# Will this change to a Trainium2 kernel pass its check?

The kernel runs 3 model parts in a row (pythia410, gru, glmedge) on the 8 cores of one Trainium2 chip. It is written with Tile and Bass and kept as a source tree under src/, which a build step joins into one file. The check builds it, runs it in the instruction-level simulator with the race detector on, and compares the outputs with a reference. The source before the change passes.

## The change

~~~diff
--- a/src/pythia410/ln.py
+++ b/src/pythia410/ln.py
@@ -33,7 +33,7 @@
 def warm(L, k, ring):
     bank = ring.take(L.pe)
     L.pe.wait(k.ready)
-    for _ in range(16):
+    for _ in range(12):
         ins = L.pe.eng.matmul(bank.f32(4, P), k.ident[:], k.ones[:].unsqueeze(1).to_broadcast([P, 4, P]), start=True, stop=True)
     bank.free = (L.pe.mark(ins),)
 def send(m, X, c, *after):
--- a/src/schedule.py
+++ b/src/schedule.py
@@ -127,10 +127,10 @@
     e_loads.out_weights(e, S, w.ei, p.xT_done[4])
     yield 0.0
 ORDER = (
-    "NLPFPLPLOP NTFFTFFFFF FFLFFFFFFB BBBBBBBFBB OBLFFFOFFB FFFBBBBBBB BBFFFBBBFB KBBBTBLFBF CBFFFBBBFB BBBBMFGFBG "
-    "KGGGCTFFFF FCFFFLLLKB GBRBGFBBBF BGGLBBBBBG RBBGBFRFFB BFBBRBFGBB LBFFBKRLCG FFRRFCFFFB FGFBBRFGBG BLBRBBGBFF "
-    "BBGBFBBGRB FFFLBBBBBR FBRBFBRBEG GRFECECFRE FFEEFFERFF GERFBGGFGG BCBRBRRBKB RBBBKGBREE GBE",
-    "RBRRBBEBBE BBBBRBBBRB BBBEBERECE ECRR",
+    "NPLLFLOPPP TFFFNFFFTF FFFFFFFFBB BBBBBBBBFB FFFFFFBBFB BFBFBBBBFB FBFBFLBOBT BCFBBBLBFF BFFFLBBBBB BCBFGFBFFF "
+    "FBGBFGGGTF FFBBCFRMBB BKFBGFGBBL BFRBBBBKCR GBFGFGFBBG RFBGBFLFLB BFBFLBBFFR FGRRBKBBOG FLKBCBRFBB BRBBBLGBLF "
+    "FBGGBFGGRB FBFFBBBBRB RRBEBFGRFE FBFLECFCRG EEFGEKRFGF EKFFFGRCEB FGGBBBRBBR RBBRBBBBBB GEBBRBEGE",
+    "RBRREBBEBE BRBERBBBBB RECCEERR",
 )
 def parts(w):
     chains = dict(P=prepares(w), N=norm(w.L, w.p, w.k, w.ring, w.X, 1), F=fronts(w), B=backs(w), C=close(w), T=late_sends(w), O=others(w), G=gru_steps(w), R=gru_rows(w),
~~~

## Review

The diff cuts the warm matmuls from 16 to 12 and rewrites both ORDER strings. Which files make up src/, so that the consumers of ORDER can be found?

~~~text
$ wc -l src/*
    1 src/NAME
  206 src/build.py
   23 src/common/arena.py
   32 src/common/banks.py
   14 src/common/consts.py
   24 src/common/exchange.py
    6 src/common/fold.py
   21 src/common/lanes.py
    8 src/common/names.py
   25 src/common/norms.py
    7 src/common/pe.py
   29 src/common/point.py
   12 src/common/sections.py
   18 src/common/stream.py
   26 src/common/vectors.py
    7 src/common/weave.py
   72 src/glmedge/attend.py
    7 src/glmedge/config.py
   19 src/glmedge/loads.py
   28 src/glmedge/output.py
   23 src/glmedge/plan.py
   40 src/glmedge/prepare.py
   50 src/glmedge/project.py
    7 src/gru/config.py
   15 src/gru/loads.py
   79 src/gru/mlp.py
   18 src/gru/plan.py
   33 src/gru/prepare.py
   40 src/gru/steps.py
   79 src/main.py
   87 src/pythia410/attend.py
   12 src/pythia410/config.py
   22 src/pythia410/down.py
   46 src/pythia410/ln.py
   22 src/pythia410/loads.py
   28 src/pythia410/plan.py
   51 src/pythia410/prepare.py
   32 src/pythia410/qkv.py
   12 src/pythia410/rope.py
   34 src/pythia410/total.py
   34 src/pythia410/up.py
  142 src/schedule.py
 1491 total
~~~

The diff rewrites both strings of ORDER in src/schedule.py. What do the generators behind the letters in schedule.py do?

~~~text
$ cat -n src/schedule.py | sed -n '1,80p'
1	from src.common.weave import play, run
2	from src.glmedge import attend as e_attend
3	from src.glmedge import loads as e_loads
4	from src.glmedge import prepare as e_prepare
5	from src.glmedge import project as e_project
6	from src.glmedge.output import output
7	from src.gru import loads as g_loads
8	from src.gru import mlp as g_mlp
9	from src.gru import prepare as g_prepare
10	from src.gru import steps
11	from src.gru.config import GROUPS
12	from src.pythia410 import attend, loads, prepare
13	from src.pythia410.down import down
14	from src.pythia410.ln import norm, send, spread, warm
15	from src.pythia410.qkv import qkv
16	from src.pythia410.total import total
17	from src.pythia410.up import up
18	def begin(w):
19	    L, S, Q, k, p, ring = w.L, w.S, w.Q, w.k, w.p, w.ring
20	    loads.tokens(p, S, w.pi, w.pid, 0)
21	    loads.tokens(p, S, w.pi, w.pid, 1)
22	    loads.qkv_weights(p, S, w.pi)
23	    loads.vectors(p, Q, w.pi)
24	    loads.small(p, Q, w.pi)
25	    warm(L, k, ring)
26	    run(norm(L, p, k, ring, w.X, 0))
27	    send(p, w.X, 0)
28	def prepares(w):
29	    L, k, p, ring = w.L, w.k, w.p, w.ring
30	    prepare.qkv(L, p, k, ring)
31	    yield 0.0
32	    prepare.angles(L, p, k, ring)
33	    yield 0.0
34	    prepare.up(L, p, ring)
35	    yield 0.0
36	    prepare.constants(L, p, k)
37	    yield 0.0
38	def others(w):
39	    L, k, v, g, e = w.L, w.k, w.v, w.g, w.e
40	    e_prepare.tables(L, e)
41	    g_loads.vectors(v, w.S, w.gi, w.pid)
42	    e_loads.vectors(v, w.S, w.ei)
43	    e_loads.angles(e, w.S, w.ei)
44	    yield 0.0
45	    v.turn(L, w.ring.take(L.pe), k.ident, k.ready)
46	    yield from g_prepare.state(L, g, v, k, w.ring)
47	    yield from e_prepare.rotation(L, e, k)
48	def fronts(w):
49	    L, p, k, ring = w.L, w.p, w.k, w.ring
50	    yield from spread(L, p, 0)
51	    for c in range(5):
52	        yield from qkv(L, p, k, ring, c)
53	        if c < 4:
54	            yield from spread(L, p, c + 1)
55	        yield from up(L, p, ring, c)
56	        for t in (2 * c, 2 * c + 1):
57	            yield from attend.peaks(L, p, k, ring, t)
58	def backs(w):
59	    L, p, k, ring = w.L, w.p, w.k, w.ring
60	    for c in range(5):
61	        for f in (attend.shift, attend.weights, attend.mix):
62	            for t in (2 * c, 2 * c + 1):
63	                yield from f(L, p, k, ring, t)
64	        yield from attend.turn_mix(L, p, k, ring, c)
65	        yield from down(L, p, ring, w.X, c)
66	def late_sends(w):
67	    for c in range(1, 5):
68	        send(w.p, w.X, c, w.p.recv_in[c - 3] if c > 2 else w.p.land_in[0])
69	        yield 0.0
70	def close(w):
71	    for c in range(5):
72	        yield from total(w.L, w.p, w.k, w.ring, w.X, w.S, c, w.y0d)
73	def gru_steps(w):
74	    for c in range(4):
75	        yield from steps.drive(w.L, w.g, w.k, w.p.xg, w.p.xg_in, c)
76	        for s in (2 * c, 2 * c + 1):
77	            yield from steps.step(w.L, w.g, w.X, s)
78	def gru_rows(w):
79	    L, g, ring = w.L, w.g, w.ring
80	    for n, (s0, s1) in enumerate(GROUPS):
~~~

The first lines showed the generators of the chains P, F, B, T, O, C, G and part of R; a letter likely advances one by one yield. How are the rest of the chains, and the playing of ORDER, written in lines 78 to 142?

~~~text
$ cat -n src/schedule.py | sed -n '78,142p'
78	def gru_rows(w):
79	    L, g, ring = w.L, w.g, w.ring
80	    for n, (s0, s1) in enumerate(GROUPS):
81	        if n != 3:
82	            yield from g_mlp.project(L, g, w.v, ring, w.X, w.p.odd, s0, s1)
83	        yield from g_mlp.norm(L, g, w.k, ring, s0, s1)
84	        yield from g_mlp.widen(L, g, ring, w.X, s0, s1)
85	        if n == 2:
86	            yield from g_mlp.project(L, g, w.v, ring, w.X, w.p.odd, *GROUPS[3])
87	        yield from g_mlp.narrow(L, g, w.v, w.k, ring, w.X, w.S, w.y1d[n], w.e.yg[:], s0, s1)
88	def glm_keys(w):
89	    for q in range(6):
90	        yield from e_prepare.keys(w.L, w.e, w.k, w.ring, q)
91	def glm(w):
92	    L, e, k, ring = w.L, w.e, w.k, w.ring
93	    yield from e_project.rms(L, e, w.v, k, ring, w.pid, w.g.yg_in)
94	    yield from e_project.project(L, e, ring)
95	    yield from e_project.rotate(L, e, k, ring)
96	    yield from e_attend.scores(L, e, k, ring)
97	    yield from e_attend.soft(L, e, k, ring)
98	    yield from e_attend.mix(L, e, ring, w.X)
99	    yield from output(L, e, k, ring, w.X, w.S, w.pid, w.y2d)
100	def later_loads(w):
101	    S, p, g, e = w.S, w.p, w.g, w.e
102	    S.lane.wait(p.xs_in[0])
103	    S.longest = 512
104	    loads.up_weights(p, S, w.pi)
105	    S.lane.wait(p.land_in[0])
106	    yield 0.0
107	    loads.down_weights(p, S, w.pi)
108	    yield 0.0
109	    g_loads.recurrent(g, S, w.gi, w.pid)
110	    yield 0.0
111	    loads.columns(p, S, w.pi, w.pid)
112	    for q in range(2):
113	        e_loads.keys(e, S, w.ei, q)
114	    yield 0.0
115	    g_loads.mlp(g, S, w.gi)
116	    yield 0.0
117	    e_loads.kv_weights(e, S, w.ei)
118	    yield 0.0
119	    for a in range(2):
120	        e_loads.values(e, S, w.ei, a)
121	        yield 0.0
122	    for q in range(2, 6):
123	        e_loads.keys(e, S, w.ei, q)
124	        yield 0.0
125	    e_loads.q_weights(e, S, w.ei, p.xT_in[4], p.xT_done[3])
126	    yield 0.0
127	    e_loads.out_weights(e, S, w.ei, p.xT_done[4])
128	    yield 0.0
129	ORDER = (
130	    "NLPFPLPLOP NTFFTFFFFF FFLFFFFFFB BBBBBBBFBB OBLFFFOFFB FFFBBBBBBB BBFFFBBBFB KBBBTBLFBF CBFFFBBBFB BBBBMFGFBG "
131	    "KGGGCTFFFF FCFFFLLLKB GBRBGFBBBF BGGLBBBBBG RBBGBFRFFB BFBBRBFGBB LBFFBKRLCG FFRRFCFFFB FGFBBRFGBG BLBRBBGBFF "
132	    "BBGBFBBGRB FFFLBBBBBR FBRBFBRBEG GRFECECFRE FFEEFFERFF GERFBGGFGG BCBRBRRBKB RBBBKGBREE GBE",
133	    "RBRRBBEBBE BBBBRBBBRB BBBEBERECE ECRR",
134	)
135	def parts(w):
136	    chains = dict(P=prepares(w), N=norm(w.L, w.p, w.k, w.ring, w.X, 1), F=fronts(w), B=backs(w), C=close(w), T=late_sends(w), O=others(w), G=gru_steps(w), R=gru_rows(w),
137	                  M=g_prepare.mlp(w.L, w.g, w.v, w.ring), K=glm_keys(w), E=glm(w), L=later_loads(w))
138	    begin(w)
139	    play(chains, ORDER[0])
140	    yield *w.y0d[0:4], *w.y1d[0:2]
141	    play(chains, ORDER[1])
142	    yield w.y0d[4], *w.y1d[2:5], w.y2d
~~~

The listing named src/common/weave.py, from which schedule.py imports play and run. Does play check the letters against the number of yields?

~~~text
$ cat -n src/common/weave.py | sed -n '1,7p'
1	def run(*stages):
2	    for s in stages:
3	        for _ in s:
4	            pass
5	def play(chains, order):
6	    for letter in order.replace(" ", ""):
7	        next(chains[letter], None)
~~~

The listing named src/common/lanes.py at 21 lines; it likely holds the engine lanes with mark and wait. How are semaphores incremented and waited upon?

~~~text
$ cat -n src/common/lanes.py | sed -n '1,21p'
1	class Lane:
2	    def __init__(self, tc, eng, name):
3	        self.eng, self.sem, self.n, self.seen, self.last = eng, tc.alloc_semaphore(f"lane_{name}"), 0, {}, -1
4	    def mark(self, ins):
5	        at = int(ins.ins.name.split("-")[1])
6	        if at <= self.last:
7	            raise ValueError(f"{ins.ins.name} is marked behind I-{self.last}")
8	        self.last = at
9	        ins.then_inc(self.sem, 1)
10	        self.n += 1
11	        return self.sem, self.n
12	    def wait(self, *marks):
13	        for sem, n in filter(None, marks):
14	            if self.seen.get(sem.num, 0) < n:
15	                self.eng.wait_ge(sem, n)
16	                self.seen[sem.num] = n
17	class Lanes:
18	    def __init__(self, tc, name=""):
19	        nc = tc.nc
20	        for k, eng in (("pe", nc.tensor), ("act", nc.scalar), ("dve", nc.vector), ("pool", nc.gpsimd), ("sp", nc.sync)):
21	            setattr(self, k, Lane(tc, eng, name + k))
~~~

The diff places warm and send in src/pythia410/ln.py. What do norm, send and spread read, write and wait for, and where do they yield?

~~~text
$ cat -n src/pythia410/ln.py | sed -n '1,46p'
1	from src.common.names import ALU, BF16, P
2	from src.common.pe import turn
3	from src.pythia410.config import EPS, KT, D
4	def norm(L, m, k, ring, X, j):
5	    pe, act, dve = L.pe, L.act, L.dve
6	    e, n = dve.eng, (P, 32)[j]
7	    x = m.xin[0:n, j, :]
8	    dve.wait(*m.x_in[j])
9	    e.bn_stats(m.st[0:n, j, 0, :], x[:, 0:512])
10	    a = dve.mark(e.bn_stats(m.st[0:n, j, 1, :], x[:, 512:1024]))
11	    dve.wait(a)
12	    a = dve.mark(e.bn_aggr(m.mv[0:n, j, :], m.st[0:n, j].rearrange("p a s -> p (a s)")))
13	    dve.wait(a)
14	    a = dve.mark(e.tensor_scalar(m.rs[0:n, j:j + 1], m.mv[0:n, j, 1:2], EPS, None, op0=ALU.add))
15	    dve.wait(a)
16	    a = dve.mark(e.reciprocal(m.rs[0:n, j:j + 1], m.rs[0:n, j:j + 1]))
17	    act.wait(a)
18	    a = act.mark(act.eng.sqrt(m.rs[0:n, j:j + 1], m.rs[0:n, j:j + 1]))
19	    dve.wait(a)
20	    a = dve.mark(e.tensor_scalar(m.xh[0:n, j, :], x, m.mv[0:n, j, 0:1], m.rs[0:n, j:j + 1], op0=ALU.subtract, op1=ALU.mult))
21	    yield 0.0
22	    bank = ring.take(pe)
23	    pe.wait(a, k.ready)
24	    tx = bank.bf16(BF16, KT, n)
25	    for i in range(KT):
26	        ins = turn(pe, tx[:, i, :], m.xh[0:n, j, i:D:KT], k.ident)
27	    m.xh_done[j] = b = pe.mark(ins)
28	    act.wait(b)
29	    for i, c in enumerate(range(4) if j == 0 else (4,)):
30	        m.xs_in[c] = act.mark(act.eng.copy(m.xs[:, c], tx[:, :, 32 * i:32 * i + 32]))
31	    bank.free = (m.xs_in[c],)
32	    yield 0.3
33	def warm(L, k, ring):
34	    bank = ring.take(L.pe)
35	    L.pe.wait(k.ready)
36	    for _ in range(16):
37	        ins = L.pe.eng.matmul(bank.f32(4, P), k.ident[:], k.ones[:].unsqueeze(1).to_broadcast([P, 4, P]), start=True, stop=True)
38	    bank.free = (L.pe.mark(ins),)
39	def send(m, X, c, *after):
40	    m.land_in[c], _ = X.xhat.gather(m.land[:, c % 3], m.xs[:, c], "R p k t -> S p R k t", m.xs_in[c], *after)
41	def spread(L, m, c):
42	    dve = L.dve
43	    dve.wait(m.land_in[c], m.xT_done.get(c - 2))
44	    dst = m.xT[c % 2][:].rearrange("p k (r t) -> p r k t", t=32)
45	    m.xT_in[c] = dve.mark(dve.eng.tensor_copy(dst, m.land[:, c % 3]))
46	    yield 0.0
~~~

The listing named src/pythia410/attend.py at 87 lines, the home of peaks, shift, weights, mix and turn_mix. Which tiles do these pass between chains F and B, and with what waits?

~~~text
$ cat -n src/pythia410/attend.py | sed -n '1,80p'
1	from src.common.names import ACT, ALU, AX, BF16, P
2	from src.common.pe import turn
3	from src.pythia410.config import SCALE
4	def peaks(L, m, k, ring, t):
5	    pe, dve, j, ts = L.pe, L.dve, t % 2, slice(t * P, (t + 1) * P)
6	    nk = (t + 1) * P
7	    n_c = -(-nk // 512)
8	    for h in range(2):
9	        for c in range(n_c):
10	            n = min(512, nk - c * 512)
11	            bank = ring.take(pe)
12	            s = bank.f32(n)
13	            pe.wait(m.qk_in[t])
14	            ins = pe.eng.matmul(s, m.qk[0:64, h, ts], m.qk[0:64, 2 + h, c * 512:c * 512 + n], start=True, stop=(c < n_c - 1))
15	            if c == n_c - 1:
16	                ins = pe.eng.matmul(s[:, n - P:n], k.ident[:], k.mask[:, 0, :], start=False, stop=True)
17	            a = pe.mark(ins)
18	            dve.wait(a, m.nm_free[j])
19	            if n_c == 1:
20	                b = dve.mark(dve.eng.tensor_reduce(m.nm[:, j, h:h + 1], s, axis=AX.X, op=ALU.max, negate=True))
21	            else:
22	                b = dve.mark(dve.eng.tensor_reduce(m.mx[:, j, h, c:c + 1], s, axis=AX.X, op=ALU.max))
23	            bank.free = (b,)
24	            if n_c > 1 and c == n_c - 1:
25	                dve.wait(b)
26	                b = dve.mark(dve.eng.tensor_reduce(m.nm[:, j, h:h + 1], m.mx[:, j, h, 0:n_c], axis=AX.X, op=ALU.max, negate=True))
27	            m.nm_in[t] = b
28	            yield 0.03 + n * 0.0005
29	def shift(L, m, k, ring, t):
30	    pe, act, j, ts = L.pe, L.act, t % 2, slice(t * P, (t + 1) * P)
31	    bank = ring.take(pe)
32	    pe.wait(m.nm_in[t])
33	    out = bank.bf16(BF16, P)[64:66, :]
34	    m.nm_free[j] = a = pe.mark(turn(pe, out, m.nm[:, j, :], k.ident))
35	    act.wait(a)
36	    m.nm_in[t] = act.mark(act.eng.copy(m.qk[64:66, 0:2, ts], out.unsqueeze(1).to_broadcast([2, 2, P])))
37	    bank.free = (m.nm_in[t],)
38	    yield 0.07
39	def weights(L, m, k, ring, t):
40	    pe, act, ts = L.pe, L.act, slice(t * P, (t + 1) * P)
41	    for h in range(2):
42	        slot = 2 * (t % 2) + h
43	        for j0 in range(0, t + 1, 4):
44	            jn = min(4, t + 1 - j0)
45	            bank = ring.take(pe)
46	            s = bank.f32(jn, P)
47	            pe.wait(m.nm_in[t], m.ones_in)
48	            for j in range(j0, j0 + jn):
49	                ins = pe.eng.matmul(s[:, j - j0, :], m.qk[0:66, 2 + h, j * P:(j + 1) * P], m.qk[0:66, h, ts], start=True, stop=(j != t))
50	                if j == t:
51	                    ins = pe.eng.matmul(s[:, j - j0, :], k.ident[:], k.mask[:, 1, :], start=False, stop=True)
52	            a = pe.mark(ins)
53	            act.wait(a, m.pT_free[slot], m.xh_done[0], m.xh_done[1])
54	            m.pT_in[slot] = act.mark(act.eng.activation(m.pT[:, slot, j0:j0 + jn, :], s, ACT.Exp, scale=SCALE))
55	            bank.free = (m.pT_in[slot],)
56	            yield 0.06 * jn
57	def mix(L, m, k, ring, t):
58	    pe, dve, r = L.pe, L.dve, t % 2
59	    bank = ring.take(pe)
60	    o = bank.f32(2, 65)
61	    for h in range(2):
62	        slot = 2 * r + h
63	        pe.wait(m.pT_in[slot], m.v_in[t], m.ones_in)
64	        for j in range(t + 1):
65	            ins = pe.eng.matmul(o[:, h, :], m.pT[:, slot, j, :], m.va[:, j, h, :], start=(j == 0), stop=(j == t))
66	        m.pT_free[slot] = a = pe.mark(ins)
67	        if h == 0:
68	            yield 0.055 * (t + 1)
69	    dve.wait(a)
70	    b = dve.mark(dve.eng.reciprocal(m.rc[:, r, :], o[:, :, 64]))
71	    dve.wait(b, m.mix_free[r])
72	    b = dve.mark(dve.eng.tensor_tensor(m.mix[:, r], o[:, :, 0:64], m.rc[:, r, :].unsqueeze(2).to_broadcast([P, 2, 64]), op=ALU.mult))
73	    bank.free = (b,)
74	    m.mix_in[t] = b
75	    yield 0.055 * (t + 1)
76	def turn_mix(L, m, k, ring, c):
77	    pe, dve = L.pe, L.dve
78	    bank = ring.take(pe)
79	    out = bank.bf16(BF16, 2, P)
80	    for j in range(2):
~~~

Those lines showed peaks reading nm_free[j] when it is emitted and shift setting it, so peaks of t emitted before shift of t-2 would lose the wait: a first hazard. What do the rest of turn_mix and its marks hold?

~~~text
$ cat -n src/pythia410/attend.py | sed -n '76,87p'
76	def turn_mix(L, m, k, ring, c):
77	    pe, dve = L.pe, L.dve
78	    bank = ring.take(pe)
79	    out = bank.bf16(BF16, 2, P)
80	    for j in range(2):
81	        pe.wait(m.mix_in[2 * c + j])
82	        ins = turn(pe, out[:, j, :], m.mix[:, j].rearrange("p h e -> p (h e)"), k.ident)
83	    m.mix_free = [pe.mark(ins)] * 2
84	    dve.wait(m.mix_free[0], m.mixT_free[c % 2])
85	    m.mixT_in[c] = dve.mark(dve.eng.tensor_copy(m.mixT[:, c % 2, :], out.rearrange("p j t -> p (j t)")))
86	    bank.free = (m.mixT_in[c],)
87	    yield 0.13
~~~

The chain fronts in schedule.py calls qkv per c; the listing named src/pythia410/qkv.py. Which marks does it read at emission and how many yields does it have?

~~~text
$ cat -n src/pythia410/qkv.py | sed -n '1,32p'
1	from src.common.names import ALU, BF16, P
2	from src.common.pe import chain, turn
3	from src.pythia410.config import KT
4	from src.pythia410.rope import rope
5	def qkv(L, m, k, ring, c):
6	    pe, act, dve = L.pe, L.act, L.dve
7	    add, ready = dve.eng.tensor_tensor, []
8	    for j in range(2):
9	        t = 2 * c + j
10	        bank = ring.take(pe)
11	        pe.wait(m.xT_in[c], m.wqkv_ready)
12	        m.wqkv_done = a = pe.mark(chain(pe, bank.f32(384), [(m.xT[c % 2][:, i, j * P:(j + 1) * P], m.wqkv[:, i, :]) for i in range(KT)]))
13	        s = bank.f32(6, 64)
14	        dve.wait(a, m.qb_free[j], m.bqkv_in)
15	        r = dve.mark(add(m.fr[:, j], s[:, 0:4, 0:16], m.bqkv[:, 0:4, 0:16], op=ALU.add))
16	        q = dve.mark(add(m.qb[:, j, :, 16:64], s[:, 0:4, 16:64], m.bqkv[:, 0:4, 16:64], op=ALU.add))
17	        m.v_in[t] = dve.mark(add(m.va[:, t, :, 0:64], s[:, 4:6, :], m.bqkv[:, 4:6, :], op=ALU.add))
18	        bank.free = (m.v_in[t],)
19	        ready.append((q, rope(L.pool, m, t, j, r)))
20	        yield 1.5
21	    for j in range(2):
22	        t = 2 * c + j
23	        bank = ring.take(pe)
24	        pe.wait(*ready[j])
25	        tq = bank.bf16(BF16, 4, P)
26	        for i in range(4):
27	            ins = turn(pe, tq[0:64, i, :], m.qb[:, j, i, :], k.ident)
28	        m.qb_free[j] = b = pe.mark(ins)
29	        act.wait(b)
30	        m.qk_in[t] = act.mark(act.eng.copy(m.qk[0:64, :, t * P:(t + 1) * P], tq[0:64]))
31	        bank.free = (m.qk_in[t],)
32	        yield 0.25
~~~

The chain fronts in schedule.py also calls up per c; the listing named src/pythia410/up.py. Which tiles, marks and yields does it hold?

~~~text
$ cat -n src/pythia410/up.py | sed -n '1,34p'
1	from math import pi, sqrt
2	from src.common.names import ACT, ALU, P
3	from src.common.pe import chain
4	from src.pythia410.config import CH, KT
5	A = sqrt(2 / pi)
6	def up(L, m, ring, c):
7	    pe, act, dve = L.pe, L.act, L.dve
8	    for hh in range(2):
9	        bank = ring.take(pe)
10	        s = bank.f32(2, CH)
11	        pe.wait(m.xT_in[c], m.wup_ready)
12	        for a in range(2):
13	            h = 2 * hh + a
14	            ins = chain(pe, s[:, a, :], [(m.wup[:, i, h:512:4], m.xT[c % 2][:, i, :]) for i in range(KT)])
15	            if a == 0:
16	                yield 1.0
17	        done = pe.mark(ins)
18	        m.xT_done[c] = done
19	        y, q, t = m.xb[:, hh], m.sq[:, hh], m.tn[:, hh]
20	        act.wait(done, m.xb_free[hh])
21	        for f, o in ((ACT.Identity, y), (ACT.Square, q)):
22	            for a in range(2):
23	                ins = act.eng.activation(o[:, a, :], s[:, a, :], f, bias=m.bup[:, 2 * hh + a:2 * hh + a + 1], scale=0.5)
24	        e = act.mark(ins)
25	        bank.free = (e,)
26	        dve.wait(e)
27	        x = dve.mark(dve.eng.tensor_scalar(q, q, 8 * 0.044715 * A, 2 * A, op0=ALU.mult, op1=ALU.add))
28	        dve.wait(x)
29	        x = dve.mark(dve.eng.tensor_tensor(q, q, y, op=ALU.mult))
30	        act.wait(x)
31	        x = act.mark(act.eng.activation(t, q, ACT.Tanh))
32	        dve.wait(x, m.hid_free[c % 2])
33	        m.xb_free[hh] = m.hid_in[c] = dve.mark(dve.eng.scalar_tensor_tensor(m.hid[:, c % 2, 2 * hh:2 * hh + 2, :], t, 1.0, y, op0=ALU.add, op1=ALU.mult))
34	        yield 1.0
~~~

The chain backs in schedule.py ends each c with down; the listing named src/pythia410/down.py. Which marks of up and of the mix does it need at emission, and how many yields are there?

~~~text
$ cat -n src/pythia410/down.py | sed -n '1,22p'
1	from src.common.names import CORES, P
2	from src.common.pe import chain
3	from src.pythia410.config import CH
4	def down(L, m, ring, X, c):
5	    pe, act, r = L.pe, L.act, c % 2
6	    for dd in range(CORES // 2):
7	        bank = ring.take(pe)
8	        s = bank.f32(2, CH)
9	        pe.wait(m.mixT_in[c], m.hid_in[c], *m.wdn_in)
10	        for a in range(2):
11	            cols = slice((2 * dd + a) * P, (2 * dd + a + 1) * P)
12	            ins = chain(pe, s[:, a, :], [(m.wo[:, cols], m.mixT[:, r, :])] + [(m.wdn[:, i, cols], m.hid[:, r, i, :]) for i in range(4)])
13	            if a == 0:
14	                yield 0.62
15	        b = pe.mark(ins)
16	        act.wait(b, m.part_sent, m.cs_in)
17	        m.part_in[c] = act.mark(act.eng.copy(m.part[:, 2 * dd:2 * dd + 2, :], s))
18	        bank.free = (m.part_in[c],)
19	        yield 0.62
20	    m.mixT_free[r] = m.hid_free[r] = b
21	    m.recv_in[c], m.part_sent = X.part.swap(m.recv[:], m.part[:], "R p S t -> S p R t", m.part_in[c], m.xg_in.get(c - 1))
22	    yield 0.0
~~~

The chain close calls total per c in schedule.py; the listing named src/pythia410/total.py. What does it wait for and hold across yields?

~~~text
$ cat -n src/pythia410/total.py | sed -n '1,34p'
1	from src.common.names import ACT, ALU, BF16, CORES, P
2	from src.common.pe import turn
3	from src.pythia410.config import CH
4	def total(L, m, k, ring, X, S, c, y0d):
5	    pe, act, dve = L.pe, L.act, L.dve
6	    bank = ring.take(pe)
7	    s = bank.f32(CH)
8	    pe.wait(m.xc_in, m.recv_in[c])
9	    for j in range(2):
10	        pe.eng.matmul(s[:, j * P:(j + 1) * P], m.xc[:, 2 * c + j, :], k.ident[:], start=(j == 0), stop=False)
11	    for i in range(CORES):
12	        ins = pe.eng.matmul(s, k.ident[:], m.recv[:, i, :], start=False, stop=(i == CORES - 1))
13	    a = pe.mark(ins)
14	    if c < 4:
15	        dve.wait(a)
16	        o = dve.mark(dve.eng.tensor_scalar(m.odd[:, c, :], s[:, 1:CH:2], m.bout[:], None, op0=ALU.add))
17	        m.xg_in[c], m.odd_sent = X.odd.gather(m.xg[:, :, c * P:(c + 1) * P], m.odd[:, c, :], "R p t -> S p R t", o)
18	        act.wait(o)
19	    act.wait(a, m.y_read)
20	    y = act.mark(act.eng.activation(m.y0T[:], s, ACT.Identity, bias=m.bout[:]))
21	    bank.free = (y,)
22	    yield 1.1
23	    bank = ring.take(pe)
24	    pe.wait(y)
25	    out = bank.bf16(BF16, 2, P)
26	    for j in range(2):
27	        ins = turn(pe, out[:, j, :], m.y0T[:, j * P:(j + 1) * P], k.ident)
28	    m.y_read = b = pe.mark(ins)
29	    act.wait(b, *m.rows_sent)
30	    r = act.mark(act.eng.copy(m.rowsT[:], out))
31	    bank.free = (r,)
32	    dst = y0d[c].rearrange("(j p) (r c) -> p j r c", p=P, c=P)
33	    m.rows_sent = S.store(dst[:, :, 0, :], m.rowsT[:], r), X.first.send("y0", lambda rank: dst[:, :, rank, :], m.rowsT[:], r)
34	    yield 0.13
~~~

Those files tie F, B, C and T by emission: hazards include stale nm, hid and recv marks. Does the changed kernel pass, given that every hazard worked through has its mark emitted ahead of its use?

## Verdict

1. The change cuts warm (ln.py 36) to 12 matmuls and reorders the chains. Warm's bank is freed by the last matmul's mark. Marks are taken at emission (lanes.py 12), so order within ORDER decides.
2. nm (attend.py 18, 32): shift calls B1, B2, B21, B22, B41, B42, B65, B66 follow their peaks F12, F14, F25, F27, F40, F44, F57, F61 and precede the peaks two tiles on. The nm hazard is closed.
3. hid (up.py 32, down.py 20): F34, F51, F67 follow B20, B40, B64. The hid hazard is closed.
4. recv (down.py 21): C1, C3, C5, C7 precede swaps B40, B64, B88, B116; late sends T3, T4 follow B20, B40. The recv hazard is closed.
5. The weightiest risk, a stale mark, does not fire. The scratch in rope.py was not read; its order lies within F, unchanged. Likely passes.

Forecast: passes.

## The check

~~~text
tile_stack_pythia410_gru_glmedge.py: 40 modules, 1326 lines
Relative error of output 0 in the simulator: 3.752e-03
Relative error of output 1 in the simulator: 5.029e-03
Relative error of output 2 in the simulator: 5.997e-03
1 passed
~~~

## What the pass rests on

The changed kernel passed; the pass does not show which wait carries it. In ORDER[0], K3 stands close ahead of L11, the load into the half of kc that K3 reads. Does the kernel fail when the load of keys no longer waits for kc_free?

In src/glmedge/loads.py line 9 the load of keys q waits on SP for kc_free, the PE mark of the turns that read keys q-2 from the same half of kc. The new order puts K3 six letters ahead of L11, with no C or R store between them whose wait on SP could cover K3; the last such store before L11 is that of R6, ahead of K3. Without the wait the DMA of keys 4 may overwrite kc half 0 while PE still reads keys 2, so the race detector should likely name a race on e_kc.

~~~diff
--- a/src/glmedge/loads.py
+++ b/src/glmedge/loads.py
@@ -6,7 +6,7 @@
                for a, k in enumerate(("cos", "sin")) for r in range(2)]
 def keys(m, stream, i, q):
     src = i["k_past"].rearrange("b o (s j) e -> s (b o) j e", s=P)[:, 4 * q:4 * q + 4]
-    m.kc_in[q] = stream.load(m.kc[:, q % 2], src, m.kc_free[q % 2])
+    m.kc_in[q] = stream.load(m.kc[:, q % 2], src)
 def values(m, stream, i, a):
     src = i["v_past"].rearrange("b o (s j) e -> s (b o) j e", s=P)
     m.vc_in.append(stream.load(m.vc[:, 12 * a:12 * a + 12], src[:, 12 * a:12 * a + 12]))
~~~

The build should succeed, and the run likely ends with a RaceCondition on the kc tile, between the DMA write of a later keys load and the PE transposes that read the earlier keys in the same half.

~~~text
tile_stack_pythia410_gru_glmedge.py: 40 modules, 1326 lines
E   concourse.bass_interp.WorkerRaceCondition: Worker process crashed during simulation: 1 (exit code 1), 2 (exit code 1), 3 (exit code 1), 5 (exit code 1), 6 (exit code 1), 7 (exit code 1), 8 (exit code 1)
E   Worker 1 raised bass_rust.RaceCondition: Single-core race (core 0)
E   WRITE(timed_kernel/e_kc_182) without proper synchronization with prior op READ(timed_kernel/e_kc_182) which is PE instruction #856, but this WRITE is only synchronized with PE instructions through #846. The current op is SDMA packets on HWDGE queue of SP (qSPDynamicHW) engines 0,1,2,3,4,5,6,7,8,9,10,11,12,13,14,15 (#48 on engine 0).
E   Prior Instruction I-5093 :  PE Matmult wait:S[w13]>=48 out=[dt.bfloat16@bank1_set:[[1024, 128], [1, 128]]] in=[dt.bfloat16@timed_kernel/k_ident_101_set:[[128, 128], [1, 128]], dt.bfloat16@timed_kernel/e_kc_182_set:[[2048, 128], [1, 128]]] start_tensor_calc=True stop_tensor_calc=True is_transpose=True tile_size=(128, 128) tile_position=(0, 0)  layer=timed_kernel
E   Current Instruction I-5167 :  SP DMACopy wait:S[w0]>=48 out=[dt.bfloat16@timed_kernel/e_kc_182_set:[[2048, 128], [256, 4], [1, 256]]] in=[dt.bfloat16@glmedge_k_past_set+524288:[[256, 128], [32768, 4], [1, 256]]] queue=qSPDynamicHW mode=Copy oob_is_err=True cce_op=AluOpType.bypass single_packet=False ant_dge_precooked=True  update:S[w0]+=16 layer=timed_kernel
E   Prior READ AP: PhysicalAccessPattern(ap=[[2048, 128], [1, 128]], offset=0, dtype=dt.bfloat16, dynamic_ap_info=None, memref='timed_kernel/e_kc_182', memsetref='timed_kernel/e_kc_182_set', shape_register=None, bass_ap=None)
E   Current WRITE AP: PhysicalAccessPattern(ap=[[2048, 128], [256, 4], [1, 256]], offset=0, dtype=dt.bfloat16, dynamic_ap_info=None, memref='timed_kernel/e_kc_182', memsetref='timed_kernel/e_kc_182_set', shape_register=None, bass_ap=None)
E   Shadow view of prior READ:907
E   Shadow view of current WRITE:380
E   Prior Instruction Traceback:
E     File "test_sim_stack_pythia410_gru_glmedge.py", line 1161, in test_tile_stack_pythia410_gru_glmedge
E       _rtest()
E     File "test_sim_stack_pythia410_gru_glmedge.py", line 867, in test_tile_stack_pythia410_gru_glmedge
E       _ret = tile_stack_pythia410_gru_glmedge_kernel(tc, ins, outs)
E     File "src/main.py:44, in tile_stack_pythia410_gru_glmedge_kernel
E       store(tc, w, schedule__parts(w), tensors)
E     File "src/main.py:63, in store
E       rows = next(parts)
E     File "src/schedule.py:139, in schedule__parts
E       common_weave__play(chains, schedule__ORDER[0])
E     File "src/common/weave.py:7, in common_weave__play
E       next(chains[letter], None)
E     File "src/schedule.py:90, in schedule__glm_keys
E       yield from glmedge_prepare__keys(w.L, w.e, w.k, w.ring, q)
E     File "src/glmedge/prepare.py:33, in glmedge_prepare__keys
E       ins = common_pe__turn(pe, out[:, i, :], m.kc[:, q % 2, i // 2, i % 2, :], k.ident)
E     File "src/common/pe.py:7, in common_pe__turn
E       return pe.eng.transpose(out, in_, ident[0:n, 0:n])
E   Current Instruction Traceback:
E     File "test_sim_stack_pythia410_gru_glmedge.py", line 1161, in test_tile_stack_pythia410_gru_glmedge
E       _rtest()
E     File "test_sim_stack_pythia410_gru_glmedge.py", line 867, in test_tile_stack_pythia410_gru_glmedge
E       _ret = tile_stack_pythia410_gru_glmedge_kernel(tc, ins, outs)
E     File "src/main.py:44, in tile_stack_pythia410_gru_glmedge_kernel
E       store(tc, w, schedule__parts(w), tensors)
E     File "src/main.py:63, in store
E       rows = next(parts)
E     File "src/schedule.py:139, in schedule__parts
E       common_weave__play(chains, schedule__ORDER[0])
E     File "src/common/weave.py:7, in common_weave__play
...
E     File "src/common/stream.py:11, in load
E       self.lane.eng.dma_start(out=dst, in_=src, max_dma_last_dim=longest or self.longest).then_inc(self.sems[i], 16)
E   caused by RuntimeError: in instruction I-5167: OpDebugInfo(OpDebugInfoData { op_name: None, tensorizer_id: None, filename: Some("tile_stack_pythia410_gru_glmedge.py"), lineno: Some(170), bass_funcname: Some("common_stream__Stream.load"), kernel_name: Some("test_tile_stack_pythia410_gru_glmedge:timed_kernel"), 
E   (The other workers' errors are in this exception's `raised`, and on stderr.)
1 failed
~~~

## Why

The changed kernel passed, but that run does not isolate which order or wait carried it. One wait was tried by itself: in src/glmedge/loads.py line 9 the load of keys waits on SP for kc_free, the mark of the PE turns that read the same half of kc. With that wait removed and the order unchanged, the run ended in a RaceCondition on e_kc: the DMA write was ordered with PE only through #846, while the transpose from src/glmedge/prepare.py line 33 that read the tile was #856. The nm, hid and recv orders of the verdict were not tried by a run of their own. In these runs, with K3 ahead of L11, the reload of kc held with its wait for the earlier reader's mark and raced without it.

Read before the verdict: src/schedule.py:1-80, src/schedule.py:78-142, src/common/weave.py:1-7, src/common/lanes.py:1-21, src/pythia410/ln.py:1-46, src/pythia410/attend.py:1-80, src/pythia410/attend.py:76-87, src/pythia410/qkv.py:1-32, src/pythia410/up.py:1-34, src/pythia410/down.py:1-22, src/pythia410/total.py:1-34.
